# Will this change to a Trainium2 kernel pass its check?

The kernel runs 3 model parts in a row (gemma1b, dsv2, olmo1) on the 8 cores of one Trainium2 chip. It is written with Tile and Bass and kept as a source tree under src/, which a build step joins into one file. The check builds it, runs it in the instruction-level simulator with the race detector on, and compares the outputs with a reference. The source before the change passes.

## The change

~~~diff
--- a/src/schedule.py
+++ b/src/schedule.py
@@ -174,10 +174,10 @@
     d_attend.mix(k, 0, 1, 7)
     finish.rows(k, 0, (4, 5))
     lift_half(k, 1, (4, 5, 0, 1))
-    stream_for_mlp(k, 2)
     k.m["kT free"] = k.m["up done", 2]
     for chunk, free in ((0, k.m["query", 1, 1]), (1, k.m["query", 1, 1]), (2, [k.m["kn", 1, 1], k.m["d_v", 1]])):
         o_inputs.load_keys(k, chunk, free)
+    stream_for_mlp(k, 2)
     d_attend.scores(k, 1, 0, 4)
     d_attend.scores(k, 1, 1, 5)
     d_attend.softmax(k, 1, (4, 5))
@@ -189,17 +189,18 @@
     d_attend.mix(k, 1, 1, 7)
     d_out.w_o(k, 0, 4)
     d_out.residual(k, 0, 4)
-    turn_keys(k, (0, 1), 0)
+    warm(k, 3, 0)
     d_out.send(k, 0, 2)
-    turn_keys(k, (0, 1), 1, 2, 3)
+    turn_keys(k, (0, 1), 0, 1, 2)
     d_out.w_o(k, 1, 5)
     stream_for_mlp(k, 3)
-    for chunk in (3, 4, 5):
-        o_inputs.load_keys(k, chunk, k.m["d_out", 1] if chunk == 3 else k.m["keys read", chunk - 4])
+    o_inputs.load_keys(k, 3, k.m["d_out", 1])
     d_out.residual(k, 1, 5)
-    turn_keys(k, (6, 7), 4)
+    warm(k, 3, 0)
     d_out.send(k, 1, 2)
-    turn_keys(k, (6, 7), 5)
+    turn_keys(k, (6, 7), 3, 4, 5)
+    for chunk in (4, 5):
+        o_inputs.load_keys(k, chunk, k.m["keys read", chunk - 4])
     finish.rows(k, 1, (2, 3))
     o_project.prepare(k)
     d_mlp.zero_rows(k)
~~~

## Review

The change moves stream_for_mlp(k, 2) behind three load_keys, regroups turn_keys and delays load_keys 4 and 5. This read asks how the schedule around these lines is laid out.

~~~text
$ cat -n src/schedule.py | sed -n '125,204p'
125	    finish.end(k, 1, 7)
126	    late(6)
127	    finish.send(k, 1, 4)
128	    act_tables.use(k, "gelu")
129	    mlp.late_act(k, 2)
130	    act_tables.use(k, "exp")
131	def queries(k, g, banks):
132	    for part, bank in zip((2, 0, 1), banks):
133	        project.query_tile(k, g, part, bank)
134	    project.rotate_queries(k, g, banks[0])
135	def lift_half(k, g, banks):
136	    a, b, c, d = banks
137	    lift.latent_squares(k, g)
138	    lift.keys(k, g, 0, a)
139	    lift.keys(k, g, 1, b)
140	    lift.latent_scales(k, g, c)
141	    lift.values(k, g, d)
142	    lift.scale_keys(k, g, 0, a)
143	    lift.scale_keys(k, g, 1, b)
144	def turn_keys(k, banks, *halves):
145	    for n in halves:
146	        o_keys.turn_half(k, n // 2, n % 2, banks[n % 2], n % 2 == 1)
147	def stream_for_mlp(k, part):
148	    if part == 0:
149	        for k0 in (4, 8):
150	            d_inputs.load_up(k, "gate", k0, k0 + 4, k.m["y", 0])
151	    elif part == 1:
152	        for name, k0 in (("gate", 12), ("up", 0), ("up", 4), ("up", 8), ("up", 12)):
153	            d_inputs.load_up(k, name, k0, k0 + 4, k.m["kvT", 0])
154	    elif part == 2:
155	        d_inputs.load_down(k, range(3), k.m["d_mix", 0])
156	    else:
157	        d_inputs.load_down(k, (3, 4, 5), k.m["xg", 0])
158	def dsv2_attention(k):
159	    project.latents(k, 0, 4)
160	    project.rotate_keys(k, 0, 3)
161	    queries(k, 0, (5, 6, 7))
162	    gemma1b_down(k, 2)
163	    stream_for_mlp(k, 1)
164	    lift_half(k, 0, (4, 5, 2, 3))
165	    d_attend.scores(k, 0, 0, 6)
166	    d_attend.scores(k, 0, 1, 7)
167	    d_attend.softmax(k, 0, (6, 7))
168	    project.latents(k, 1, 4)
169	    project.rotate_keys(k, 1, 3)
170	    queries(k, 1, (5, 0, 1))
171	    d_attend.turn_probs(k, 0, 0, 2)
172	    d_attend.turn_probs(k, 0, 1, 3)
173	    d_attend.mix(k, 0, 0, 6)
174	    d_attend.mix(k, 0, 1, 7)
175	    finish.rows(k, 0, (4, 5))
176	    lift_half(k, 1, (4, 5, 0, 1))
177	    stream_for_mlp(k, 2)
178	    k.m["kT free"] = k.m["up done", 2]
179	    for chunk, free in ((0, k.m["query", 1, 1]), (1, k.m["query", 1, 1]), (2, [k.m["kn", 1, 1], k.m["d_v", 1]])):
180	        o_inputs.load_keys(k, chunk, free)
181	    d_attend.scores(k, 1, 0, 4)
182	    d_attend.scores(k, 1, 1, 5)
183	    d_attend.softmax(k, 1, (4, 5))
184	    finish.start(k, 2, 0)
185	    finish.end(k, 2, 1)
186	    d_attend.turn_probs(k, 1, 0, 2)
187	    d_attend.turn_probs(k, 1, 1, 3)
188	    d_attend.mix(k, 1, 0, 6)
189	    d_attend.mix(k, 1, 1, 7)
190	    d_out.w_o(k, 0, 4)
191	    d_out.residual(k, 0, 4)
192	    turn_keys(k, (0, 1), 0)
193	    d_out.send(k, 0, 2)
194	    turn_keys(k, (0, 1), 1, 2, 3)
195	    d_out.w_o(k, 1, 5)
196	    stream_for_mlp(k, 3)
197	    for chunk in (3, 4, 5):
198	        o_inputs.load_keys(k, chunk, k.m["d_out", 1] if chunk == 3 else k.m["keys read", chunk - 4])
199	    d_out.residual(k, 1, 5)
200	    turn_keys(k, (6, 7), 4)
201	    d_out.send(k, 1, 2)
202	    turn_keys(k, (6, 7), 5)
203	    finish.rows(k, 1, (2, 3))
204	    o_project.prepare(k)
~~~

The change touches load_keys, turn_keys, stream_for_mlp and warm.

~~~text
$ grep -rnE 'load_keys|turn_keys|stream_for_mlp|def warm|keys read|kT free|"d_out"|def lift_half' src
src/olmo1/inputs.py:3:def load_keys(k, chunk, after):
src/olmo1/keys.py:8:    k.m["keys read", chunk] = t
src/olmo1/keys.py:12:    lane.wait(t, k.m["kT free"])
src/schedule.py:135:def lift_half(k, g, banks):
src/schedule.py:144:def turn_keys(k, banks, *halves):
src/schedule.py:147:def stream_for_mlp(k, part):
src/schedule.py:163:    stream_for_mlp(k, 1)
src/schedule.py:177:    stream_for_mlp(k, 2)
src/schedule.py:178:    k.m["kT free"] = k.m["up done", 2]
src/schedule.py:180:        o_inputs.load_keys(k, chunk, free)
src/schedule.py:192:    turn_keys(k, (0, 1), 0)
src/schedule.py:194:    turn_keys(k, (0, 1), 1, 2, 3)
src/schedule.py:196:    stream_for_mlp(k, 3)
src/schedule.py:198:        o_inputs.load_keys(k, chunk, k.m["d_out", 1] if chunk == 3 else k.m["keys read", chunk - 4])
src/schedule.py:200:    turn_keys(k, (6, 7), 4)
src/schedule.py:202:    turn_keys(k, (6, 7), 5)
src/schedule.py:210:    o_inputs.load_values(k, 2, k.m["keys read", 2])
src/schedule.py:223:    turn_keys(k, (4, 5), 6, 7)
src/schedule.py:224:    o_inputs.load_values(k, 3, k.m["keys read", 3])
src/schedule.py:226:    turn_keys(k, (4, 5), 8, 9)
src/schedule.py:232:    turn_keys(k, (6, 7), 10, 11)
src/schedule.py:234:        o_inputs.load_values(k, part, k.m["keys read", part + 4])
src/schedule.py:279:    stream_for_mlp(k, 0)
src/common/warm.py:2:def warm(k, n, bank):
src/dsv2/out.py:13:            k.m["d_out", g] = mm(k, k.banks.acc(bank, 128, 128, 128 * m), sb["d_wo"][:, j, 128 * m : 128 * m + 128],
src/dsv2/out.py:18:    dve.wait(k.m["d_out", g], k.m["gains"])
~~~

The last results placed load_keys in src/olmo1/inputs.py and the setting of "keys read" in src/olmo1/keys.py. The question is how turn_half sets "keys read" and which waits it carries.

~~~text
$ cat -n src/olmo1/keys.py | sed -n '1,60p'
1	from src.common.ops import act_copy, copy, turn
2	from src.olmo1.config import CHUNK, PLACES
3	def turn_half(k, chunk, part, bank, on_act):
4	    sb = k.sb
5	    k.pe.wait(k.m["keys", chunk], k.banks.free[bank])
6	    for i in range(8):
7	        t = turn(k, k.banks.turn(bank, 128, 128, 128 * i), sb["o_keys"][:, chunk % PLACES, 8 * part + i, :], k.c["ident"], mark=i == 7)
8	    k.m["keys read", chunk] = t
9	    pair = CHUNK * chunk + 8 * part
10	    out, src = sb["o_kT"][:, pair : pair + 8, :].rearrange("p a s -> p (a s)"), k.banks.turn(bank, 128, 1024)
11	    lane = k.act if on_act else k.dve
12	    lane.wait(t, k.m["kT free"])
13	    e = k.banks.free[bank] = act_copy(k, out, src) if on_act else copy(k.dve, out, src)
14	    k.m.setdefault("o_kT", []).append(e)
~~~

The search placed load_keys at line 3 of src/olmo1/inputs.py. The question is which tile load_keys uses.

~~~text
$ cat -n src/olmo1/inputs.py | sed -n '1,60p'
1	from src.common.stream import tiles
2	from src.olmo1.config import CHUNK, PLACES
3	def load_keys(k, chunk, after):
4	    h, b = divmod(CHUNK * chunk, 48)
5	    k.m["keys", chunk] = k.stream.load(k.sb["o_keys"][:, chunk % PLACES], k.ins["olmo1_k_past"][b : b + CHUNK, h, :, :].rearrange("b s e -> s b e"), after)
6	def load_projection(k, i, k0, k1, after):
7	    out, name = k.sb["o_w"][:, k0:k1, 256 * i : 256 * i + 256], "qkv"[i]
8	    k.m.setdefault(("o_w", i), []).append(k.stream.load(out, tiles(k.ins[f"olmo1_w_{name}"], k0, k1), after))
9	def load_values(k, part, after):
10	    h, b = divmod(CHUNK * part, 48)
11	    out = k.sb["o_v0"][:, CHUNK * part : CHUNK * part + CHUNK, :] if part < 4 else k.sb[f"o_v{part - 3}"][:]
12	    k.m.setdefault("o_v", []).append(k.stream.load(out, k.ins["olmo1_v_past"][b : b + CHUNK, h, :, :].rearrange("b s e -> s b e"), after))
13	def load_wo(k, after):
14	    k.m["o_wo"] = k.stream.load(k.sb["o_wo"][:], tiles(k.ins["olmo1_w_o"], 0, 16), after)
~~~

The marks and their waits depend on the machine helpers behind k. The question is which files src holds.

~~~text
$ wc -l src/*
    1 src/NAME
  206 src/build.py
    3 src/common/act_tables.py
   37 src/common/arena.py
   10 src/common/banks.py
   72 src/common/consts.py
   28 src/common/exchange.py
   17 src/common/finished.py
   34 src/common/kit.py
   29 src/common/lanes.py
   23 src/common/norms.py
   28 src/common/ops.py
   23 src/common/softmax.py
   16 src/common/stream.py
    7 src/common/warm.py
   32 src/dsv2/attend.py
    9 src/dsv2/config.py
   42 src/dsv2/fold.py
   34 src/dsv2/inputs.py
   37 src/dsv2/lift.py
   56 src/dsv2/mlp.py
   49 src/dsv2/out.py
   29 src/dsv2/plan.py
   53 src/dsv2/project.py
    9 src/dsv2/rows.py
   39 src/gemma1b/attend.py
    9 src/gemma1b/config.py
   38 src/gemma1b/finish.py
   48 src/gemma1b/inputs.py
   61 src/gemma1b/mlp.py
   43 src/gemma1b/out.py
   28 src/gemma1b/plan.py
   57 src/gemma1b/qkv.py
   18 src/gemma1b/tables.py
   45 src/gemma1b/turn_x.py
   32 src/main.py
   57 src/olmo1/attend.py
    3 src/olmo1/config.py
   14 src/olmo1/inputs.py
   14 src/olmo1/keys.py
   19 src/olmo1/out.py
   17 src/olmo1/plan.py
   47 src/olmo1/project.py
  286 src/schedule.py
 1759 total
~~~

The file list gave src/common/stream.py 16 lines. The question is which engines and semaphores stream.load uses and whether the order of loads is kept on one queue.

~~~text
$ cat -n src/common/stream.py | sed -n '1,16p'
1	from src.common.lanes import Mark
2	def tiles(dram, k0, k1, p=128):
3	    return dram[p * k0 : p * k1, :].rearrange("(k p) c -> p k c", p=p)
4	class Stream:
5	    def __init__(self, k, depth=16):
6	        self.k, self.depth, self.count = k, depth, 0
7	        self.ring = [k.tc.alloc_semaphore(f"stream{i}") for i in range(depth)]
8	    def load(self, out, in_, after=()):
9	        sp = self.k.sp
10	        sp.wait(after)
11	        turn, slot = divmod(self.count, self.depth)
12	        self.count += 1
13	        if turn:
14	            sp.wait(Mark(self.ring[slot], 16 * turn))
15	        sp.eng.dma_start(out=out, in_=in_).then_inc(self.ring[slot], 16)
16	        return Mark(self.ring[slot], 16 * (turn + 1))
~~~

The file list gave src/olmo1/plan.py 17 lines. The question is where o_keys and o_kT lie.

~~~text
$ cat -n src/olmo1/plan.py | sed -n '1,17p'
1	from src.common.kit import BF, F32
2	def place(k):
3	    row = k.sb.row
4	    row("B", 0, ("o_kT", [128, 96, 128], BF), ("o_w", [128, 16, 768], BF))
5	    row("B", 24576 + 8192, ("y2_all", [48, 8, 256], BF))
6	    row("C", 0, ("o_keys", [128, 4, 16, 128], BF))
7	    at = row("C", 0, ("o_v0", [128, 64, 128], BF), ("y1T", [128, 8, 2, 48], BF), ("o_c", [128, 16, 48], BF), ("o_sq", [128, 16, 48], BF),
8	             ("o_mix", [128, 8, 2, 48], BF))
9	    assert at <= 22656
10	    row("D", 36864, ("o_v1", [128, 16, 128], BF))
11	    at = row("D", 46272, ("o_v2", [128, 16, 128], BF), ("o_wo", [128, 16, 256], BF))
12	    assert at == 58560
13	    at = row("D", 40960, ("o_e", [96, 128], F32), ("o_p", [96, 128], BF), ("o_pT", [128, 96], BF), ("o_qk", [128, 4, 48], BF),
14	             ("o_vT", [128, 96], F32), ("o_q", [128, 96], BF), ("o_qxk", [128, 96], F32))
15	    assert at <= 43712
16	    row("D", 25600, ("o_cg", [128, 16, 48], BF))
17	    row("D", 31232, ("o_s", [128, 96], F32))
~~~

The file list gave src/dsv2/plan.py 29 lines. The question is where d_down and the other DSV2 tiles lie.

~~~text
$ cat -n src/dsv2/plan.py | sed -n '1,29p'
1	from src.common.kit import BF, F32
2	from src.dsv2.config import FF, GROUPS, PAD
3	def place(k):
4	    row = k.sb.row
5	    row("C", 0, ("d_wq", [128, 9, 384], BF), ("d_wkv", [128, 9, 192], BF), ("d_lift", [128, 4, 512], BF), ("d_wo", [128, 16, 256], BF),
6	        ("d_down", [128, 6, 2048], BF))
7	    row("C", 27264, ("d_wq_raw", [128, 16, 384], BF), ("d_wkv_raw", [128, 16, 192], BF))
8	    row("A", 0, ("d_gate", [128, 16 * FF + PAD], BF), ("d_up", [128, 16 * FF + PAD], BF))
9	    at = row("D", 43712, *((f"yr{h}", [128, 8, 11, 16], BF) for h in (0, 1)),
10	             *((f"kvT{h}", [128, 512], BF) for h in (0, 1)), *((f"kv_src{h}", [128, 64], BF) for h in (0, 1)),
11	             *((f"k_raw{h}", [128, 128], BF) for h in (0, 1)))
12	    at = row("D", at, ("qn", [128, 2, 256], BF), ("q_raw", [128, 256], BF), ("q_rot", [128, 256], BF), ("d_t1", [128, 128], F32),
13	        ("d_t2", [128, 128], F32), ("d_cosT", [128, 256], BF), ("d_sinT", [128, 256], BF), ("d_mix_src", [128, 2, 128], BF),
14	        ("k_rot", [128, 256], BF), ("kn", [128, 2, 256], BF), ("fold", [128, 384], F32))
15	    assert k.sb.at["fold"] == 58304 and at <= 60096
16	    row("D", 60096, ("x2", [128, 2, 256], F32))
17	    row("D", 0, ("lat_sq0", [128, 4, 128], BF), ("lat_r0", [128, 128], F32), ("d_prob0", [128, 2, 128], F32), ("d_probn0", [128, 2, 128], BF),
18	        ("d_probT0", [128, 2, 128], BF), ("d_v", [128, 2, 256], BF), ("d_mix0", [128, 8, 2, 128], BF))
19	    row("D", 8704, ("lat_sq1", [128, 4, 128], BF), ("lat_r1", [128, 128], F32), ("d_probn1", [128, 2, 256], BF), ("d_probT1", [128, 2, 256], BF))
20	    row("D", 13312, ("d_mix1", [128, 8, 2, 128], BF))
21	    row("D", 17408, ("xg1", [128, 8, 258], BF), ("d_prob1", [128, 2, 256], F32))
22	    row("D", 27136, ("xg0", [128, 8, 258], BF), ("xg_src", [128, 2, 258], BF))
23	    row("D", 12288, ("x2_sq", [128, 2, 256], BF))
24	    row("D", 0, ("r2", [128, 256], F32), ("d_a", [128, 6, 128], BF))
25	    row("D", 3584, ("y1_tok", [128, 2, 256], BF), *((f"d_hid{g}", [128, 6, n], BF) for g, (_, n) in enumerate(GROUPS)), ("y1b", [128, 2, 256], BF))
26	    row("D", 8704, *((f"d_y_src{g}", [128, 8, 2, n], BF) for g, (_, n) in enumerate(GROUPS)))
27	    for g, place_ in enumerate((58560, 43712, 32768)):
28	        row("D", place_, (f"d_y_dst{g}", [128, 8, 2, GROUPS[g][1]], BF))
29	    row("B", 24576, ("y1_all0", [128, 8, 256], BF), ("y1_all1", [128, 8, 256], BF))
~~~

The file list gave src/dsv2/inputs.py 34 lines. The question is what load_down writes and when its queue waits.

~~~text
$ cat -n src/dsv2/inputs.py | sed -n '1,34p'
1	import concourse.bass as bass
2	from src.common.consts import Batch
3	from src.common.kit import BF
4	from src.common.stream import tiles
5	from src.dsv2.config import FF, HIDDEN, PAD
6	def load_small(k):
7	    batch = Batch(k, k.pool, "dsv2_small")
8	    for name in ("cos", "sin"):
9	        batch.load(k.sb.tiny(f"d_{name}", [128, 2, 32], BF)[:], k.ins[f"dsv2_{name}"].rearrange("(i p) c -> p i c", p=128))
10	    k.m["dsv2_small"] = batch.mark()
11	def load_kv(k, after=()):
12	    kv, raw = tiles(k.ins["dsv2_w_kv"], 0, 16), k.sb["d_wkv_raw"]
13	    k.m["d_wkv_raw"] = [k.stream.load(raw[:, :, 0:128], kv[:, :, bass.ds((k.sp_pid // 2) * 128, 128)], after),
14	                        k.stream.load(raw[:, :, 128:192], kv[:, :, 512:576])]
15	def load_tiles(k, name, k0, k1, after=()):
16	    out = {"w_q": "d_wq_raw", "w_lift": "d_lift", "w_o": "d_wo"}[name]
17	    k.m.setdefault(("loaded", out), []).append(k.stream.load(k.sb[out][:, k0:k1, :], tiles(k.ins[f"dsv2_{name}"], k0, k1), after))
18	def load_up(k, name, k0, k1, after):
19	    out = k.sb[f"d_{name}"][:, FF * k0 : FF * k1].rearrange("p (k c) -> p k c", c=FF)
20	    k.m.setdefault(f"d_{name}", []).append(k.stream.load(out, tiles(k.ins[f"dsv2_w_{name}"], k0, k1), after))
21	def pad(k, after):
22	    k.pool.wait(after)
23	    for name in ("d_gate", "d_up"):
24	        k.m["d_pad"] = k.pool.done(k.nc.gpsimd.memset(k.sb[name][:, 16 * FF : 16 * FF + PAD], 0.0))
25	def zero_down(k, after):
26	    k.pool.wait(after)
27	    for rows in (slice(32, 64), slice(64, 128)):
28	        k.pool.wait(k.pool.last)
29	        k.m["d_down zeros"] = k.pool.done(k.nc.gpsimd.memset(k.sb["d_down"][rows, 5, :], 0.0))
30	def load_down(k, hidden, after):
31	    for j in hidden:
32	        rows = 128 if j < 5 else HIDDEN[5][1]
33	        src = k.ins["dsv2_w_down"][128 * j : 128 * j + rows, :]
34	        k.m.setdefault("d_down", []).append(k.stream.load(k.sb["d_down"][0:rows, j, :], src, [after, k.m["d_down zeros"]]))
~~~

The lines read so far leave these hazards: keys 0 to 2 lose the wait on "d_mix", 0; bank 7 gets a new writer; loads 4 and 5 move. The question is which mark covers the reads of d_wq and d_wkv.

~~~text
$ cat -n src/dsv2/project.py | sed -n '1,53p'
1	import concourse.bass as bass
2	from src.common.kit import ALU, F32
3	from src.common.ops import mm, tt
4	from src.dsv2.config import YT
5	def y_of(k, g):
6	    return k.sb[f"yr{g}"][:, :, 0:9, :]
7	def r_of(k, g):
8	    return k.sb[f"yr{g}"].bitcast(F32)[:].rearrange("p r a b -> p r (a b)")[:, :, 72:88]
9	def latents(k, g, bank):
10	    sb, out, y = k.sb, k.banks.acc(bank, 128, 192), y_of(k, g)
11	    k.pe.wait(k.m["yr", g], k.m["d_wkv"], k.banks.free[bank])
12	    for kt in range(YT):
13	        mm(k, out[:, 0:64], sb["d_wkv"][:, kt, 0:128], y[:, bass.ds(k.pe_parity * 4, 4), kt, :], kt == 0, kt == YT - 1)
14	    for kt in range(YT):
15	        t = mm(k, out[:, 64:192], sb["d_wkv"][:, kt, 64:192], y[:, :, kt, :], kt == 0, kt == YT - 1, mark=kt == YT - 1)
16	    k.dve.wait(t, k.m["yr", g])
17	    quarter = lambda a: a.rearrange("p (a b) -> p a b", a=4)
18	    e = tt(k.dve, quarter(sb[f"kv_src{g}"][:]), quarter(out[:, 0:64]), r_of(k, g)[:, bass.ds(k.dve_pid % 2 * 4, 4), :], ALU.mult)
19	    k.m["kvT", g] = k.exchange.gather(sb[f"kvT{g}"][:].rearrange("p (r t) -> p r t", r=8), sb[f"kv_src{g}"][:], "R p t -> S p R t", after=[e])
20	    every = lambda a: a.rearrange("p (a b) -> p a b", a=8)
21	    k.m["k_raw", g] = k.banks.free[bank] = tt(k.dve, every(sb[f"k_raw{g}"][64:128, :]), every(out[64:128, 64:192]), r_of(k, g)[64:128], ALU.mult)
22	def _cols(g):
23	    return slice(128 * g, 128 * g + 128)
24	def query_tile(k, g, part, bank):
25	    sb = k.sb
26	    k.pe.wait(k.m["yr", g], k.m["d_wq"], k.banks.free[bank])
27	    for kt in range(YT):
28	        t = mm(k, k.banks.acc(bank, 128, 128), sb["d_wq"][:, kt, 128 * part : 128 * part + 128], y_of(k, g)[:, :, kt, :],
29	               kt == 0, kt == YT - 1, mark=kt == YT - 1)
30	    k.dve.wait(t, k.m["yr", g])
31	    out = sb["q_raw"][:, _cols(g)] if part == 2 else sb["qn"][:, part, _cols(g)]
32	    by_core = lambda a: a.rearrange("p (a b) -> p a b", a=8)
33	    e = tt(k.dve, by_core(out), by_core(k.banks.acc(bank, 128, 128)), r_of(k, g), ALU.mult)
34	    k.m["query", g, part] = k.banks.free[bank] = e
35	def _rotate(k, out, raw, ready, bank, g, swap, twice=None):
36	    sb, dve, acc = k.sb, k.dve, k.banks.acc(bank, 128, 256)
37	    k.pe.wait(ready, k.m["consts"], k.banks.free[bank])
38	    t = mm(k, acc[:, 0:128], swap, raw, True, True, mark=twice is None)
39	    if twice is not None:
40	        t = mm(k, acc[:, 128:256], twice, raw, True, True, mark=True)
41	        raw = acc[:, 128:256]
42	    dve.wait(t, k.m["d_tables"], k.m.get("d_t free"))
43	    tt(dve, sb["d_t1"][:], raw, sb["d_cosT"][:, _cols(g)], ALU.mult)
44	    b = k.banks.free[bank] = tt(dve, sb["d_t2"][:], acc[:, 0:128], sb["d_sinT"][:, _cols(g)], ALU.mult)
45	    dve.wait(b)
46	    k.m["d_t free"] = tt(dve, out, sb["d_t1"][:], sb["d_t2"][:], ALU.add)
47	    return k.m["d_t free"]
48	def rotate_queries(k, g, bank):
49	    k.m["q_rot", g] = _rotate(k, k.sb["q_rot"][:, _cols(g)], k.sb["q_raw"][:, _cols(g)], k.m["query", g, 2], bank, g, k.c["swap64"])
50	def rotate_keys(k, g, bank):
51	    rows = slice(64, 128)
52	    raw = k.sb[f"k_raw{g}"][rows, :]
53	    k.m["k_rot", g] = _rotate(k, k.sb["k_rot"][:, _cols(g)], raw, k.m["k_raw", g], bank, g, k.c["swap_twice"][rows, :], k.c["twice"][rows, :])
~~~

Chunk 2 of o_keys lies at bytes 8192 to 12288 of row C, over d_wkv and d_lift by src/dsv2/plan.py line 5. The question is which marks cover the reads of d_lift.

~~~text
$ cat -n src/dsv2/lift.py | sed -n '1,37p'
1	from src.common.kit import ACT, ALU, F32
2	from src.common.norms import column_sums
3	from src.common.ops import activate, mm, rsqrt, tt
4	def _latents(k, g, j):
5	    return k.sb[f"kvT{g}"][:, 128 * j : 128 * j + 128]
6	def latent_squares(k, g):
7	    k.m["lat_sq", g] = []
8	    for j in range(4):
9	        out, x = k.sb[f"lat_sq{g}"][:, j, :], _latents(k, g, j)
10	        lane = (k.act, k.dve)[j % 2]
11	        lane.wait(k.m["kvT", g])
12	        k.m["lat_sq", g].append(tt(lane, out, x, x, ALU.mult) if j % 2 else activate(k, out, x, ACT.Square))
13	def keys(k, g, h, bank):
14	    w = k.sb["d_lift"][:].rearrange("p k (h c) -> p k h c", h=2)
15	    k.pe.wait(k.m["kvT", g], k.m["d_lift"], k.banks.free[bank])
16	    for j in range(4):
17	        k.m["lifted", g, h] = mm(k, k.banks.acc(bank, 128, 128), w[:, j, h, 0:128], _latents(k, g, j), j == 0, j == 3, mark=j == 3)
18	def latent_scales(k, g, bank):
19	    sb, sq = k.sb, k.sb[f"lat_sq{g}"]
20	    rows, scale = sb.tiny(f"lat_rows{g}", [128, 1], F32), sb[f"lat_r{g}"]
21	    sums, _ = column_sums(k, bank, [sq[:, j, :] for j in range(4)], sb["over512"][:], [k.m["lat_sq", g], k.m["over512"]])
22	    for j in range(4):
23	        v = mm(k, k.banks.acc(bank, 128, 1, 128), sq[:, j, :], sb["over512"][:, 0:1], j == 0, j == 3, mark=j == 3)
24	    k.act.wait(v, k.m["eps"])
25	    k.m["lat_r", g] = rsqrt(k, scale[:], scale[:], sums, 1.0, sb["eps"][:])
26	    k.m["lat_rows", g] = k.banks.free[bank] = rsqrt(k, rows[:], rows[:], k.banks.acc(bank, 128, 1, 128), 1.0, sb["eps"][:])
27	def scale_keys(k, g, h, bank):
28	    k.dve.wait(k.m["lifted", g, h], k.m["lat_r", g])
29	    out = k.sb["kn"][:, h, 128 * g : 128 * g + 128]
30	    k.m["kn", g, h] = k.banks.free[bank] = tt(k.dve, out, k.banks.acc(bank, 128, 128), k.sb[f"lat_r{g}"][:], ALU.mult)
31	def values(k, g, bank):
32	    w = k.sb["d_lift"][:].rearrange("p k (h c) -> p k h c", h=2)
33	    k.pe.wait(k.m["kvT", g], k.m["d_lift"], k.banks.free[bank])
34	    for j in range(4):
35	        t = mm(k, k.banks.acc(bank, 128, 256), _latents(k, g, j), w[:, j, :, 128:256], j == 0, j == 3, mark=j == 3)
36	    k.act.wait(t, k.m["lat_rows", g])
37	    k.m["d_v", g] = k.banks.free[bank] = activate(k, k.sb["d_v"][:, g, :], k.banks.acc(bank, 128, 256), ACT.Copy, scale=k.sb[f"lat_rows{g}"][:])
~~~

Half 3 now turns in bank 7 after mix(1, 1, 7) instead of bank 1. The question is whether mix gives banks 6 and 7 back through banks.free and who sets "d_mix", 0.

~~~text
$ cat -n src/dsv2/attend.py | sed -n '1,32p'
1	from src.common.ops import act_copy, copy, mm, turn
2	from src.common.softmax import row_softmax
3	from src.dsv2.config import SCALE
4	def scores(k, g, h, bank):
5	    sb, rot, keys, q = k.sb, slice(64 * h, 64 * h + 64), 128 * (g + 1), slice(128 * g, 128 * g + 128)
6	    k.pe.wait([(k.m["kn", i, h], k.m["k_rot", i]) for i in range(g + 1)], k.m["query", g, h], k.m["q_rot", g], k.banks.free[bank])
7	    s = k.banks.acc(bank, 128, keys)
8	    mm(k, s, sb["qn"][:, h, q], sb["kn"][:, h, 0:keys], True, False)
9	    mm(k, s, sb["q_rot"][rot, q], sb["k_rot"][rot, 0:keys], False, False)
10	    t = mm(k, s[:, keys - 128 : keys], k.c["ident"], k.c["tri"], False, True, mark=True)
11	    k.m["d_scores", g, h] = (s, t, sb[f"d_prob{g}"][:, h, :], sb[f"d_probn{g}"][:, h, :])
12	def softmax(k, g, banks):
13	    k.act.wait(k.m["y", 2].read if g else None)
14	    done, reads = row_softmax(k, f"d{g}", [k.m["d_scores", g, 0], k.m["d_scores", g, 1]], SCALE)
15	    for h in (0, 1):
16	        k.m["d_prob", g, h], k.banks.free[banks[h]] = done[h], reads[h]
17	def turn_probs(k, g, h, bank):
18	    sb = k.sb
19	    k.pe.wait(k.m["d_prob", g, h], k.banks.free[bank])
20	    for b in range(g + 1):
21	        t = turn(k, k.banks.turn(bank, 128, 128, 128 * b), sb[f"d_probn{g}"][:, h, 128 * b : 128 * b + 128], k.c["ident"], mark=b == g)
22	    k.dve.wait(t)
23	    k.m["d_probT", g, h] = k.banks.free[bank] = copy(k.dve, sb[f"d_probT{g}"][:, h, :], k.banks.turn(bank, 128, 128 * (g + 1)))
24	def mix(k, g, h, bank):
25	    sb, out = k.sb, k.banks.acc(bank, 128, 128)
26	    k.pe.wait(k.m["d_probT", g, h], [k.m["d_v", i] for i in range(g + 1)], k.banks.free[bank])
27	    for b in range(g + 1):
28	        t = mm(k, out, sb["d_v"][:, b, 128 * h : 128 * h + 128], sb[f"d_probT{g}"][:, h, 128 * b : 128 * b + 128], b == 0, b == g, mark=b == g)
29	    k.act.wait(t, k.m["d_mix", 0].read if g else None)
30	    e = k.banks.free[bank] = act_copy(k, sb["d_mix_src"][:, h, :], out)
31	    if h:
32	        k.m["d_mix", g] = k.exchange.gather(sb[f"d_mix{g}"][:], sb["d_mix_src"][:], "R p h t -> S p R h t", after=[e, k.m["y0b", 2] if g else None])
~~~

Lines of src/common/norms.py and src/olmo1/project.py were not read in full; the moved steps add no access there. The question left is whether the check accepts the kernel.

## Verdict

1. Key loads 0 to 2 now precede load_down(0 to 2) on SP and lose its wait for "d_mix", 0. Their bytes in row C, 0 to 12288 (three places of 4096), hold d_wq, d_wkv and part of d_lift. "query", 1, 1 follows the last d_wq product, after latents(1) on PE; "kn", 1, 1 and "d_v", 1 follow both d_lift products. Closed by project.py 24-34 and lift.py 13-37.
2. load_down keeps its own wait (inputs.py 34).
3. Loads 4 and 5 overwrite places 0 and 1. "keys read" 0 and 1 come from halves 1 and 3, now both built before these loads.
4. Deadlock: halves 3 to 5 need keys 1 and 2, loaded earlier on SP. No PE step before half 3 needs load 4 or 5. That closes the deadlock.
5. Banks: half 3 in bank 7 waits for mix's copy, half 5 for half 3's copy.
6. Ring slots shift, but each reuse waits for its previous load (stream.py 13-15).
7. The weightiest risk is the lost "d_mix", 0 wait; step 1 closes it. norms.py was not read; likely harmless.

Forecast: passes.

## The check

~~~text
tile_stack_gemma1b_dsv2_olmo1.py: 42 modules, 1597 lines
Relative error of output 0 in the simulator: 4.993e-03
Relative error of output 1 in the simulator: 6.619e-03
Relative error of output 2 in the simulator: 7.564e-03
1 passed
~~~

## What the pass rests on

The check passed, so the marks in line 179 of src/schedule.py as listed (178 after the change) likely carry the safety, as load_keys 0 to 2 no longer stand behind "d_mix", 0. This search asks which messages of the libraries tell of a race.

~~~text
$ grep -rnE 'RaceCondition|potentially conflicting|uninitialized' lib/concourse
(library or docs, not printed)
~~~

Line 14 of src/common/stream.py makes a load wait for the load 16 before it, which could keep keys 0 back even without its own mark. This search asks which loads stand in src/schedule.py, by line.

~~~text
$ grep -rnE 'stream\.load\(|load_(kv|tiles|up|down|keys|x|qkv|out|tables|first|second)\(k' src/schedule.py
16:    consts.load_first(k)
17:    inputs.load_x(k)
20:    inputs.load_qkv(k, "w_k")
21:    inputs.load_tables(k)
22:    inputs.load_qkv(k, "w_q")
23:    inputs.load_qkv(k, "w_v")
24:    inputs.load_out(k)
26:        inputs.load_up(k, "w_gate", k0, k0 + 3)
29:    consts.load_second(k)
58:    inputs.load_up(k, "w_up", 0, 3, k.pe.last)
59:    inputs.load_up(k, "w_up", 3, 6)
65:    inputs.load_up(k, "w_up", 6, 9, k.pe.last)
79:    d_inputs.load_kv(k, [k.m["mix"], k.m["kr", "q", 1], k.m["xo"]])
80:    d_inputs.load_tiles(k, "w_q", 0, 4)
88:    inputs.load_down(k, 0, 3, k.m["hT", 0])
89:    inputs.load_down(k, 3, 7)
90:    d_inputs.load_tiles(k, "w_q", 4, 16)
91:    d_inputs.load_tiles(k, "w_lift", 0, 4)
92:    d_inputs.load_tiles(k, "w_o", 0, 16)
94:    d_inputs.load_up(k, "gate", 0, 4, done)
150:            d_inputs.load_up(k, "gate", k0, k0 + 4, k.m["y", 0])
153:            d_inputs.load_up(k, name, k0, k0 + 4, k.m["kvT", 0])
155:        d_inputs.load_down(k, range(3), k.m["d_mix", 0])
157:        d_inputs.load_down(k, (3, 4, 5), k.m["xg", 0])
179:        o_inputs.load_keys(k, chunk, free)
197:    o_inputs.load_keys(k, 3, k.m["d_out", 1])
203:        o_inputs.load_keys(k, chunk, k.m["keys read", chunk - 4])
~~~

The libraries' stubs name RaceCondition in race_detector.pyi. The line chosen is 178, with the mark "query", 1, 1 of chunk 0. The question is whether the check fails with that mark alone gone.

The wait of key load 0 on "query", 1, 1 guards d_wq, at bytes 0 to 6912 of row C, against o_keys place 0, bytes 0 to 4096. Before the change SP had also waited for "d_mix", 0 ahead of it; after the change that wait stands behind. Without the mark the last explicit tile wait on SP is "kvT", 0, which follows latents(0) but not the query products on PE, so the load should overwrite d_wq with no order to their reads and end in a data race.

~~~diff
--- a/src/schedule.py
+++ b/src/schedule.py
@@ -175,7 +175,7 @@
     finish.rows(k, 0, (4, 5))
     lift_half(k, 1, (4, 5, 0, 1))
     k.m["kT free"] = k.m["up done", 2]
-    for chunk, free in ((0, k.m["query", 1, 1]), (1, k.m["query", 1, 1]), (2, [k.m["kn", 1, 1], k.m["d_v", 1]])):
+    for chunk, free in ((0, ()), (1, k.m["query", 1, 1]), (2, [k.m["kn", 1, 1], k.m["d_v", 1]])):
         o_inputs.load_keys(k, chunk, free)
     stream_for_mlp(k, 2)
     d_attend.scores(k, 1, 0, 4)
~~~

The check should fail: most likely a RaceCondition between the DMA of key chunk 0 into o_keys and a PE read of d_wq; if a read comes after the write, possibly the message "potentially conflicting with" on d_wq.

~~~text
tile_stack_gemma1b_dsv2_olmo1.py: 42 modules, 1597 lines
E   concourse.bass_interp.WorkerRaceCondition: Worker process crashed during simulation: 1 (exit code 1), 2 (exit code 1), 3 (exit code 1), 4 (exit code 1), 5 (exit code 1), 6 (exit code 1), 7 (exit code 1), 8 (exit code 1)
E   Worker 1 raised bass_rust.RaceCondition: Single-core race (core 0)
E   WRITE(timed_kernel/o_keys_219) without proper synchronization with prior op READ(timed_kernel/d_wq_155) which is PE instruction #1014, but this WRITE is only synchronized with PE instructions through #874. The current op is SDMA packets on HWDGE queue of SP (qSPDynamicHW) engines 0,1,2,3,4,5,6,7,8,9,10,11,12,13,14,15 (#35 on engine 0).
E   Prior Instruction I-2120 :  PE Matmult out=[dt.float32@bank5_set:[[512, 128], [1, 128]]] in=[dt.bfloat16@timed_kernel/yr1_165_set:[[1408, 128], [176, 8], [1, 16]], dt.bfloat16@timed_kernel/d_wq_155_set+256:[[3456, 128], [1, 128]]] start_tensor_calc=True stop_tensor_calc=False tile_size=(128, 128) tile_position=(0, 0)  layer=timed_kernel
E   Current Instruction I-2242 :  SP DMACopy wait:S[stream3]>=32 out=[dt.bfloat16@timed_kernel/o_keys_219_set:[[8192, 128], [128, 16], [1, 128]]] in=[dt.bfloat16@olmo1_k_past_set:[[128, 128], [32768, 16], [1, 128]]] queue=qSPDynamicHW mode=Copy oob_is_err=True cce_op=AluOpType.bypass single_packet=False ant_dge_precooked=True  update:S[stream3]+=16 layer=timed_kernel
E   Prior READ AP: PhysicalAccessPattern(ap=[[3456, 128], [1, 128]], offset=256, dtype=dt.bfloat16, dynamic_ap_info=None, memref='timed_kernel/d_wq_155', memsetref='timed_kernel/d_wq_155_set', shape_register=None, bass_ap=None)
E   Current WRITE AP: PhysicalAccessPattern(ap=[[8192, 128], [128, 16], [1, 128]], offset=0, dtype=dt.bfloat16, dynamic_ap_info=None, memref='timed_kernel/o_keys_219', memsetref='timed_kernel/o_keys_219_set', shape_register=None, bass_ap=None)
E   Shadow view of prior READ:801
E   Shadow view of current WRITE:1233
E   Prior Instruction Traceback:
E     File "test_sim_stack_gemma1b_dsv2_olmo1.py", line 1161, in test_tile_stack_gemma1b_dsv2_olmo1
E       _rtest()
E     File "test_sim_stack_gemma1b_dsv2_olmo1.py", line 867, in test_tile_stack_gemma1b_dsv2_olmo1
E       _ret = tile_stack_gemma1b_dsv2_olmo1_kernel(tc, ins, outs)
E     File "src/main.py:25, in tile_stack_gemma1b_dsv2_olmo1_kernel
E       schedule__run(k)
E     File "src/schedule.py:281, in schedule__run
E       schedule__dsv2_attention(k)
E     File "src/schedule.py:170, in schedule__dsv2_attention
E       schedule__queries(k, 1, (5, 0, 1))
E     File "src/schedule.py:133, in schedule__queries
E       dsv2_project__query_tile(k, g, part, bank)
E     File "src/dsv2/project.py:28, in dsv2_project__query_tile
E       t = common_ops__mm(k, k.banks.acc(bank, 128, 128), sb["d_wq"][:, kt, 128 * part : 128 * part + 128], dsv2_project__y_of(k, g)[:, :, kt, :],
E     File "src/common/ops.py:3, in common_ops__mm
E       inst = k.nc.tensor.matmul(out, lhsT=lhsT, rhs=rhs, start=start, stop=stop)
E   Current Instruction Traceback:
E     File "test_sim_stack_gemma1b_dsv2_olmo1.py", line 1161, in test_tile_stack_gemma1b_dsv2_olmo1
E       _rtest()
E     File "test_sim_stack_gemma1b_dsv2_olmo1.py", line 867, in test_tile_stack_gemma1b_dsv2_olmo1
E       _ret = tile_stack_gemma1b_dsv2_olmo1_kernel(tc, ins, outs)
E     File "src/main.py:25, in tile_stack_gemma1b_dsv2_olmo1_kernel
E       schedule__run(k)
E     File "src/schedule.py:281, in schedule__run
E       schedule__dsv2_attention(k)
E     File "src/schedule.py:179, in schedule__dsv2_attention
E       olmo1_inputs__load_keys(k, chunk, free)
E     File "src/olmo1/inputs.py:5, in olmo1_inputs__load_keys
E       k.m["keys", chunk] = k.stream.load(k.sb["o_keys"][:, chunk % olmo1_config__PLACES], k.ins["olmo1_k_past"][b : b + olmo1_config__CHUNK, h, :, :].rearrange("b s e -> s b e"), after)
E     File "src/common/stream.py:15, in load
E       sp.eng.dma_start(out=out, in_=in_).then_inc(self.ring[slot], 16)
E   caused by RuntimeError: in instruction I-2242: OpDebugInfo(OpDebugInfoData { op_name: None, tensorizer_id: None, filename: Some("tile_stack_gemma1b_dsv2_olmo1.py"), lineno: Some(144), bass_funcname: Some("common_stream__Stream.load"), kernel_name: Some("test_tile_stack_gemma1b_dsv2_olmo1:timed_kernel"), 
E   (The other workers' errors are in this exception's `raised`, and on stderr.)
1 failed
~~~

## Why

In src/schedule.py the moved stream_for_mlp(k, 2) leaves key load 0 without the wait on "d_mix", 0 ahead of it on SP. Its own wait on "query", 1, 1 stays, and the check passed. That mark follows the last product of queries(k, 1) that reads d_wq, and o_keys place 0 shares bytes of row C with d_wq. The try replaced the mark with () and raised RaceCondition: the o_keys write was synchronized with PE only through #874, while the d_wq read was #1014. The runs do not isolate the marks of key loads 1 and 2, the warm steps, half 3's move to bank 7, or key loads 4 and 5.

In these runs, key load 0 held where it kept its wait on "query", 1, 1, and raced where that wait was gone and "d_mix", 0 came behind it.

Read before the verdict: src/schedule.py:125-204, src/olmo1/keys.py:1-60, src/olmo1/inputs.py:1-60, src/common/stream.py:1-16, src/olmo1/plan.py:1-17, src/dsv2/plan.py:1-29, src/dsv2/inputs.py:1-34, src/dsv2/project.py:1-53, src/dsv2/lift.py:1-37, src/dsv2/attend.py:1-32.
